# Will this change to a Trainium2 kernel pass its check?

The kernel runs 3 model parts in a row (bertl, olmo1, exaone) on the 8 cores of one Trainium2 chip. It is written with Tile and Bass and kept as a source tree under src/, which a build step joins into one file. The check builds it, runs it in the instruction-level simulator with the race detector on, and compares the outputs with a reference. The source before the change passes.

## The change

~~~diff
--- a/src/bertl/ffn.py
+++ b/src/bertl/ffn.py
@@ -1,26 +1,31 @@
 from src.bertl.config import A, B, CHUNKS
 from src.common.base import ACT, P
 from src.common.order import end
-def up(k, name):
+def up(k, name, chunk):
     nc, t, g = k.nc, k.t, A if name == "A" else B
     made, done = k.pe[0], k.ac[0]
     hid, n, blocks = t[f"b_hid{name}"], 8 * g.tok, g.width // P
-    tiles = [[(q * blocks + b, f"b_xg{chunk}", (b % 2) * P + q * g.tok) for b in range(2 * i, 2 * i + 2) for q in range(g.parts)] for i, chunk in enumerate(CHUNKS[name])]
-    order = [(j, x) for x in tiles[0] for j in range(4)] if len(tiles) > 1 else []
-    order += [(j, x) for j in range(4) for x in tiles[-1]]
-    left = [8] * 4
-    with k.section(f"b_up{name}") as ends:
-        for i, (j, (kt, xg, at)) in enumerate(order):
-            ins = nc.tensor.matmul(k.bank[j][:, 0:n], t["b_wup"][:, kt, j::4], t[xg][:, :, at : at + g.tok], start=left[j] == 8, stop=left[j] == 1)
-            left[j] -= 1
-            if name == "A" and not i:
-                k.pe[1].up(ins)
-            if not left[j]:
+    xg, last = t[f"b_xg{name}{chunk}"], chunk == len(CHUNKS[name]) - 1
+    tiles = [(q * blocks + 2 * chunk + b, b * P + q * g.tok) for b in range(2) for q in range(g.parts)]
+    def step(j, i):
+        kt, at = tiles[i]
+        return nc.tensor.matmul(k.bank[j][:, 0:n], t["b_wup"][:, kt, j::4], xg[:, :, at : at + g.tok], start=not chunk and not i, stop=last and i == len(tiles) - 1)
+    with k.section(f"b_up{name}{chunk}") as ends:
+        if last:
+            for j in range(4):
+                for i in range(len(tiles)):
+                    ins = step(j, i)
                 made.up(ins)
                 nc.scalar.wait_ge(made.sem, j + 1)
                 done.up(nc.scalar.activation(hid[:, j, :], k.bank[j][:, 0:n], ACT.Gelu_apprx_tanh, bias=t["b_bup"][:, j : j + 1], scale=1.0))
-        end(ends, made, *(t[f"b_xg{chunk}"] for chunk in CHUNKS[name]), t["b_wup"])
-        end(ends, done, hid, t["b_bup"], *k.bank[0:4])
+            end(ends, done, hid, t["b_bup"], *k.bank[0:4])
+        else:
+            made.up(step(0, 0))
+            for i, j in [(i, j) for i in range(len(tiles)) for j in range(4)][1:]:
+                ins = step(j, i)
+            made.up(ins)
+            end(ends, made, *k.bank[0:4])
+        end(ends, made, xg, t["b_wup"])
 def down(k, name):
     nc, t, g = k.nc, k.t, A if name == "A" else B
     made, by_ve, by_ac = k.pe[1], k.ve[0], k.ac[1]
--- a/src/bertl/out.py
+++ b/src/bertl/out.py
@@ -2,25 +2,28 @@
 from src.common import rows, vectors
 from src.common.order import end
 BANKS = {"A": (0, 1, 2, 7), "B": (6, 4, 5)}
-def project(k):
+def residual(k):
     nc, t, made = k.nc, k.t, k.pe[0]
-    with k.section("b_project") as ends:
+    with k.section("b_residual") as ends:
         for name, g in GROUPS:
             bank, own = k.bank[BANKS[name][0]], slice(0, 64) if name == "A" else slice(64, 96)
             for q in range(g.parts):
                 nc.tensor.matmul(bank[q * g.tok : (q + 1) * g.tok, 0 : g.width], t["ident"][own, own], t["b_xo"][own, q * g.width : (q + 1) * g.width], start=True, stop=False, skip_group_check=True)
-            vectors.add(k, bank, t[f"b_vec{name}"][:, VECTORS.index("b_o"), :], g.parts, g.width)
+            made.up(vectors.add(k, bank, t[f"b_vec{name}"][:, VECTORS.index("b_o"), :], g.parts, g.width))
+            end(ends, made, bank, t[f"b_vec{name}"], t[f"sel{g.parts}"])
+        end(ends, made, t["b_xo"], t["ident"])
+def project(k):
+    nc, t, made = k.nc, k.t, k.pe[0]
+    with k.section("b_project") as ends:
         for name, g in GROUPS:
             col = 0 if name == "A" else 64
             bank = k.bank[BANKS[name][0]]
             for r in range(8):
                 for q in range(g.parts):
                     ins = nc.tensor.matmul(bank[q * g.tok : (q + 1) * g.tok, 0 : g.width], t["b_got"][:, r, col : col + g.tok], t[f"b_wo{r // 2}"][:, r % 2, q * g.width : (q + 1) * g.width], start=False, stop=r == 7, skip_group_check=True)
-                if not r and name == "A":
-                    k.pe[1].up(ins)
             made.up(ins)
-            end(ends, made, bank, t[f"b_vec{name}"], t[f"sel{g.parts}"])
-        end(ends, made, t["b_got"], t["b_xo"], t["ident"], *(t[f"b_wo{i}"] for i in range(4)))
+            end(ends, made, bank)
+        end(ends, made, t["b_got"], *(t[f"b_wo{i}"] for i in range(4)))
 def spread(k, names):
     jobs = [(k.t[f"b_{v}{n}"], k.t[f"b_vec{n}"], k.t[f"b_vec{n}"][:, VECTORS.index(v), :], g.parts) for v in names for n, g in GROUPS]
     vectors.spread(k, "b_spread" + names[0], jobs, (4, 5))
--- a/src/olmo1/close.py
+++ b/src/olmo1/close.py
@@ -2,20 +2,20 @@
 from src.common.order import after, end
 def target(k, name, half):
     return k.t[f"o_allB{half}"][:, 0, :] if name == "B" else k.t["o_y1A"][:]
-def run(k, name, half):
+def run(k, name, halves):
     nc, t = k.nc, k.t
     pe, ve = k.pe[3], k.ve[3]
-    bank, src = k.bank[7 if name == "A" else 4], t[f"o_yg{half}"][:].rearrange("p r (b c) -> p r b c", c=32)
-    part = slice(64 * half, 64 * half + 64)
-    with k.section(f"o_close{name}{half}") as ends:
+    bank = k.bank[7 if name == "A" else 4]
+    src = [t[f"o_yg{h}"][:].rearrange("p r (b c) -> p r b c", c=32) for h in range(2)]
+    part = slice(64 * halves[0], 64 * halves[-1] + 64)
+    with k.section(f"o_close{name}{halves[0]}") as ends:
         for b in range(4):
             for r in range(8):
-                for q in range(2):
-                    to = bank[64 * half + q * 32 : 64 * half + q * 32 + 32, b * P : (b + 1) * P]
-                    ins = nc.tensor.matmul(to, src[:, r, 4 * q + b, :], t["ident"][:], start=r == 0, stop=r == 7)
+                for q in range(2 * halves[0], 2 * halves[-1] + 2):
+                    ins = nc.tensor.matmul(bank[q * 32 : q * 32 + 32, b * P : (b + 1) * P], src[q // 2][:, r, (4 * q + b) % 8, :], t["ident"][:], start=r == 0, stop=r == 7)
         pe.up(ins)
         after(nc.vector, pe)
-        ve.up(nc.vector.tensor_tensor(target(k, name, half)[part, :], bank[part, :], t[f"o_x1{name}"][part, :], ALU.add))
-        end(ends, pe, t[f"o_yg{half}"], t["ident"])
-        end(ends, ve, t[f"o_allB{half}" if name == "B" else "o_y1A"], bank, t[f"o_x1{name}"])
+        ve.up(nc.vector.tensor_tensor(target(k, name, halves[0])[part, :], bank[part, :], t[f"o_x1{name}"][part, :], ALU.add))
+        end(ends, pe, *(t[f"o_yg{h}"] for h in halves), t["ident"])
+        end(ends, ve, t[f"o_allB{halves[0]}" if name == "B" else "o_y1A"], bank, t[f"o_x1{name}"])
 
--- a/src/olmo1/ffn.py
+++ b/src/olmo1/ffn.py
@@ -10,15 +10,18 @@
         for i in range(8):
             ins = step(k, name, n, j, bank, chunk, i)
     return ins
+def gates_begin(k, name):
+    made = k.pe[1]
+    with k.section(f"o_gates{name}0") as ends:
+        made.up(step(k, name, "g", 0, k.bank[0], 0, 0))
+        for i, j in [(i, j) for i in range(8) for j in range(4)][1:]:
+            ins = step(k, name, "g", j, k.bank[j], 0, i)
+        made.up(ins)
+        end(ends, made, *(k.t[f"o_wg{i}"] for i in range(0, 8, 2)), k.t[f"o_hg{name}0"], *k.bank[0:4])
 def gates(k, name):
     nc, t = k.nc, k.t
     made, acted = k.pe[0], k.ac[0]
-    with k.section(f"o_gates{name}") as ends:
-        for i in range(8):
-            for j in range(4):
-                ins = step(k, name, "g", j, k.bank[j], 0, i)
-                if not i and not j:
-                    k.pe[1].up(ins)
+    with k.section(f"o_gates{name}1") as ends:
         for j in range(8):
             if j >= 4:
                 nc.tensor.wait_ge(acted.sem, j - 3)
--- a/src/olmo1/fold.py
+++ b/src/olmo1/fold.py
@@ -2,7 +2,7 @@
 from src.common.order import end
 def run(k, n):
     nc, t = k.nc, k.t
-    raw, col = t[f"o_raw{n}"], 256 * "qkv".index(n)
+    raw, out = t[f"o_raw{n}"], t[f"o_wf{n}"]
     half, whole = k.ac[2], k.ve[2]
     with k.section(f"o_fold{n}") as ends:
         for u in range(8):
@@ -11,6 +11,6 @@
                 nc.scalar.wait_ge(whole.sem, u - 3)
             half.up(nc.scalar.activation(tmp, raw[:, u, :], ACT.Copy, scale=t["cols"][:, u : u + 1]))
             nc.vector.wait_ge(half.sem, u + 1)
-            whole.up(nc.vector.scalar_tensor_tensor(t["o_wf"][:, u, col : col + 256], raw[:, 8 + u, :], t["cols"][:, 8 + u : 9 + u], tmp, ALU.mult, ALU.add))
-        end(ends, whole, raw, t["o_wf"], t["o_fold"], t["cols"])
+            whole.up(nc.vector.scalar_tensor_tensor(out[:, u, :], raw[:, 8 + u, :], t["cols"][:, 8 + u : 9 + u], tmp, ALU.mult, ALU.add))
+        end(ends, whole, raw, out, t["o_fold"], t["cols"])
 
--- a/src/olmo1/plan.py
+++ b/src/olmo1/plan.py
@@ -3,7 +3,7 @@
 def table():
     raw = (("q", 119, "b_up", "b_close"), ("k", 139, "b_up", "b_close"), ("v", 131, "b_close", "o_enter"))
     rows = [(f"o_raw{n}", at * KB, (P, 16, 256), BF, first, last) for n, at, first, last in raw]
-    rows += [("o_wf", 163 * KB, (P, 8, 768), BF, "b_out", "o_qkv"), ("o_fold", 127 * KB, (P, 4, 256), F32, "b_out", "o_enter")]
+    rows += [*((f"o_wf{n}", (163 + 4 * i) * KB, (P, 8, 256), BF, "b_out", "o_qkv") for i, n in enumerate("qkv")), ("o_fold", 127 * KB, (P, 4, 256), F32, "b_out", "o_enter")]
     rows += [(f"o_cs{i}", (179 + i) * KB, (P, 4, P), BF, "start", "b_flip") for i in range(2)]
     rows += [("vecs", 181 * KB, (48, P), BF, "start", "b_flip"), ("cols", 205 * KB + 512, (P, 48), F32, "b_flip", "end")]
     rows += [("o_cst", 193 * KB, (P, 2, 512), BF, "b_flip", "o_qkv")]
--- a/src/olmo1/qkv.py
+++ b/src/olmo1/qkv.py
@@ -7,7 +7,7 @@
     made, swapped, valued, _ = k.pe
     raw, out_v = k.ac[0], k.ac[1]
     first, turned = k.ve[0], k.ve[1]
-    wf, cst = t["o_wf"], t["o_cst"]
+    cst = t["o_cst"]
     rope = t["o_rope"]
     qbank, sbank, vbank = [k.bank[i] for i in (0, 1, 4, 5)], [k.bank[i] for i in (6, 7)], [k.bank[i] for i in (2, 3)]
     with k.section("o_qkv") as ends:
@@ -15,16 +15,15 @@
             return [(4 * q + 2 * chunk + b, b * 128 + q * 64) for b in range(2) for q in range(2)]
         def project(u, chunk):
             h, n = TURNED[u]
-            col = (0 if n == "q" else 256) + 128 * h
             for i, (kt, at) in enumerate(tiles(chunk)):
-                ins = nc.tensor.matmul(qbank[u][:], wf[:, kt, col : col + 128], t[f"o_ng{chunk}"][:, :, at : at + 64], start=not chunk and not i, stop=bool(chunk) and i == 3)
+                ins = nc.tensor.matmul(qbank[u][:], t[f"o_wf{n}"][:, kt, 128 * h : 128 * h + 128], t[f"o_ng{chunk}"][:, :, at : at + 64], start=not chunk and not i, stop=bool(chunk) and i == 3)
             return ins
         def values(i, chunk):
             for r in range(4):
                 part = slice(r % 2 * 64, r % 2 * 64 + 64)
                 for j, (kt, at) in enumerate(tiles(chunk)):
                     first = not chunk and not j and r < 2
-                    ins = nc.tensor.matmul(vbank[i][part, r // 2 * 256 : r // 2 * 256 + 256], t[f"o_ng{chunk}"][:, 4 * i + r, at : at + 64], wf[:, kt, 512:768], start=first, stop=bool(chunk) and j == 3, skip_group_check=True)
+                    ins = nc.tensor.matmul(vbank[i][part, r // 2 * 256 : r // 2 * 256 + 256], t[f"o_ng{chunk}"][:, 4 * i + r, at : at + 64], t["o_wfv"][:, kt, :], start=first, stop=bool(chunk) and j == 3, skip_group_check=True)
             return ins
         def swap(u):
             nc.tensor.wait_ge(raw.sem, u + 1)
@@ -67,7 +66,7 @@
             k.ve[2].up(second)
             nc.vector.wait_ge(k.ve[2].sem, u + 1)
             turned.up(nc.vector.tensor_tensor(t[f"o_{n}{h}"][:], rope[:, 2, :], rope[:, 3, :], ALU.add))
-        end(ends, swapped, t["o_ng0"], t["o_ng1"], wf, t["swap"])
+        end(ends, swapped, t["o_ng0"], t["o_ng1"], *(t[f"o_wf{n}"] for n in "qkv"), t["swap"])
         end(ends, raw, *qbank)
         end(ends, out_v, t["o_v"], *vbank)
         end(ends, turned, rope, cst, *sbank, *(t[f"o_{n}{h}"] for h, n in TURNED))
--- a/src/schedule.py
+++ b/src/schedule.py
@@ -30,11 +30,11 @@
     bridge(k, 7, 14)
     b_flip.run(k)
     b_attend.run(k)
-    o_tables.run(k)
-    bridge(k, 7, 10)
     with meeting(k, [t["b_got"]]) as m:
         scatter(m, 0, t["b_got"][:], t["b_mix"][:])
     b_out.spread(k, ("g_a", "b_a"))
+    b_out.residual(k)
+    bridge(k, 7, 8)
     b_out.project(k)
     with meeting(k, [t[f"b_xg{c}"] for c in ("A0", "A1", "B0")]) as m:
         for i, (n, g) in enumerate(GROUPS):
@@ -43,14 +43,16 @@
                 gather(m, 2 * i + j, t[f"b_xg{c}"][:], t[f"b_x1t{c}"][:])
             if n == "A":
                 b_out.spread(k, ("g_m", "b_m"))
-                bridge(k, 3, 14)
-                o_loads.projections(k, "qk", gate=(k.pe[1], 1))
+                o_tables.run(k)
+                bridge(k, 3, 10)
+                o_loads.projections(k, "qk", gate=(k.pe[0], 1))
                 o_loads.output(k, 0, 4)
-                b_ffn.up(k, "A")
+                b_ffn.up(k, n, 0)
+        b_ffn.up(k, "A", 1)
     with meeting(k, [t["b_ygA"], t["b_ygB"]]) as m:
         for i, n in enumerate("AB"):
             if i:
-                b_ffn.up(k, n)
+                b_ffn.up(k, n, 0)
             b_ffn.down(k, n)
             scatter(m, i, t[f"b_yg{n}"][:], t[f"b_yp{n}"][:])
             o_fold.run(k, "qk"[i])
@@ -61,9 +63,9 @@
         o_enter.run(k)
         for c in range(2):
             gather(m, c, t[f"o_ng{c}"][:], t[f"o_nt{c}"][:])
+    o_fold.run(k, "v")
     b_close.run(k, "B")
     o_enter.residual(k)
-    o_fold.run(k, "v")
     bridge(k, 7, 8)
 def olmo1(k):
     t = k.t
@@ -88,12 +90,13 @@
             for c in range(2):
                 gather(m, 2 * i + c, t[f"o_hg{n}{c}"][:], t[f"o_ht{n}{c}"][:])
             if n == "A":
+                o_loads.hidden(k, "g", (1, 3, 5, 7), gate=(k.pe[0], 1), piece=512)
                 e_keys.run(k)
-                o_loads.hidden(k, "g", (1, 3, 5, 7), gate=(k.pe[1], 1))
-                o_loads.hidden(k, "u", range(8))
+                o_loads.hidden(k, "u", range(8), gate=(k.pe[1], 1))
                 o_loads.down(k)
                 e_loads.queries(k)
-                o_ffn.gates(k, "A")
+                o_ffn.gates_begin(k, n)
+    o_ffn.gates(k, "A")
     o_ffn.ups(k, "A")
     for n, g in GROUPS:
         store_y0(k, g, 256 if n == "A" else 0, t[f"b_y0{n}"], y0[n])
@@ -123,29 +126,28 @@
 def group_b(k):
     t = k.t
     e_loads.small(k)
-    o_ffn.gate_up(k, "B", 0, 4)
-    o_close.run(k, "A", 0)
-    o_close.run(k, "A", 1)
+    o_ffn.gate_up(k, "B", 0, 3)
+    o_close.run(k, "A", (0, 1))
     with meeting(k, [t["e_xg"]], "e") as m:
         e_qkv.enter(k)
         gather(m, 0, t["e_xg"][:], t["e_xs"][:])
     e_loads.past(k, "v", gate=(k.pe[0], 1))
     e_loads.tiles(k, "e_wo", "exaone_w_o")
-    o_ffn.gate_up(k, "B", 4, 7)
+    o_ffn.gate_up(k, "B", 3, 6)
     e_qkv.run(k)
-    o_ffn.gate_up(k, "B", 7, 10)
+    o_ffn.gate_up(k, "B", 6, 10)
     e_attend.turn(k)
     e_attend.scores(k)
     e_loads.tiles(k, "e_wg", "exaone_w_gate")
     e_loads.up(k, 0, 3)
-    o_ffn.gate_up(k, "B", 10, 14)
+    o_ffn.gate_up(k, "B", 10, 13)
     e_attend.flip(k)
     e_attend.mix(k)
     e_loads.up(k, 3, 4)
     with meeting(k, [t["e_parts0"]], "e") as m:
         e_out.partial(k, "a", "e_wo", 2, "e_mT")
         gather(m, 0, t["e_parts0"][:], t["e_part"][:])
-    o_ffn.gate_up(k, "B", 14, 16)
+    o_ffn.gate_up(k, "B", 13, 16)
     with meeting(k, [t["o_allA"]], "first_A") as m:
         send_rows(k, m, 0)
     e_loads.tiles(k, "e_wd", "exaone_w_down", gate=(k.pe[3], 1))
@@ -164,7 +166,7 @@
         gather(m, 0, t["e_parts1"][:], t["e_part"][:])
     with meeting(k, [t["o_yg1"]]) as m:
         o_ffn.down(k, "B", 10, 14)
-        o_close.run(k, "B", 0)
+        o_close.run(k, "B", (0,))
         o_ffn.down(k, "B", 14, 16)
         scatter(m, 0, t["o_yg1"][:], t["o_yp1"][:])
     with meeting(k, [t["o_allB0"], t["o_allB1"]], "first_B") as m:
@@ -172,7 +174,7 @@
         store_rows(k, "B", (0, 1))
         e_out.total(k, "m", "e_parts1")
         e_out.add_norm(k, "m", 32)
-        o_close.run(k, "B", 1)
+        o_close.run(k, "B", (1,))
         send_rows(k, m, 1, 1)
     e_close.run(k)
     k.stores.put(k.outs[2][:, :], t["e_row"][:].rearrange("i h p c -> i (h p c)"))
~~~

## Review

This look asks which files src holds, so that the section helper and the semaphore class can be located.

~~~text
$ wc -l src/*
    1 src/NAME
  146 src/bertl/attend.py
   29 src/bertl/close.py
    8 src/bertl/config.py
   46 src/bertl/ffn.py
   25 src/bertl/flip.py
   25 src/bertl/loads.py
   42 src/bertl/out.py
   38 src/bertl/plan.py
  206 src/build.py
   23 src/common/arena.py
   10 src/common/base.py
   49 src/common/consts.py
   15 src/common/exchange.py
   20 src/common/first.py
   31 src/common/order.py
   49 src/common/rows.py
   48 src/common/softmax.py
   19 src/common/stream.py
   18 src/common/vectors.py
   11 src/common/warm.py
   91 src/exaone/attend.py
   15 src/exaone/close.py
    2 src/exaone/config.py
   22 src/exaone/ffn.py
   25 src/exaone/keys.py
   18 src/exaone/loads.py
   54 src/exaone/out.py
   24 src/exaone/plan.py
   56 src/exaone/qkv.py
   22 src/main.py
   68 src/olmo1/attend.py
   20 src/olmo1/close.py
    4 src/olmo1/config.py
   26 src/olmo1/enter.py
  101 src/olmo1/ffn.py
   15 src/olmo1/fold.py
   24 src/olmo1/loads.py
   38 src/olmo1/out.py
   41 src/olmo1/plan.py
   75 src/olmo1/qkv.py
   21 src/olmo1/tables.py
  179 src/schedule.py
 1800 total
~~~

The list shows 42 Python files and src/NAME, with src/schedule.py at 179 lines and src/common/order.py as a likely home of ordering. This look asks in which order the schedule runs its sections and what surrounds the changed calls.

~~~text
$ cat -n src/schedule.py | sed -n '1,80p'
1	from src.bertl import attend as b_attend, close as b_close, ffn as b_ffn, flip as b_flip, loads as b_loads, out as b_out
2	from src.bertl import plan as b_plan
3	from src.bertl.config import CHUNKS, GROUPS
4	from src.common import consts
5	from src.common.base import BF
6	from src.common.exchange import gather, meeting, scatter
7	from src.common.first import Stores, to_first
8	from src.common.warm import bridge
9	from src.exaone import attend as e_attend, close as e_close, ffn as e_ffn, keys as e_keys, loads as e_loads, out as e_out
10	from src.exaone import plan as e_plan, qkv as e_qkv
11	from src.olmo1 import attend as o_attend, close as o_close, enter as o_enter, ffn as o_ffn, fold as o_fold, loads as o_loads, out as o_out
12	from src.olmo1 import plan as o_plan, qkv as o_qkv, tables as o_tables
13	LIFE = ["start", "b_flip", "b_qkv", "b_attend", "b_out", "b_up", "b_down", "b_close", "o_enter", "o_qkv", "o_attend", "o_out", "e_keys"]
14	LIFE += ["o_ffnA", "o_closeA", "e_qkv", "e_attend", "e_flip", "e_mix", "o_upB", "e_out", "e_norm", "e_ffn", "o_downB", "o_closeB", "e_close", "end"]
15	def place(k, arena):
16	    for table in (consts.table("start", "end"), b_plan.table(), o_plan.table(), e_plan.table()):
17	        arena.place(table, LIFE)
18	def run(k):
19	    k.stores = Stores(k)
20	    bertl(k)
21	    olmo1(k)
22	    group_b(k)
23	def bertl(k):
24	    t = k.t
25	    b_loads.first(k)
26	    consts.make(k.nc, t)
27	    b_loads.vectors(k)
28	    o_loads.first(k)
29	    b_loads.second(k, gate=(k.pe[2], 2))
30	    bridge(k, 7, 14)
31	    b_flip.run(k)
32	    b_attend.run(k)
33	    o_tables.run(k)
34	    bridge(k, 7, 10)
35	    with meeting(k, [t["b_got"]]) as m:
36	        scatter(m, 0, t["b_got"][:], t["b_mix"][:])
37	    b_out.spread(k, ("g_a", "b_a"))
38	    b_out.project(k)
39	    with meeting(k, [t[f"b_xg{c}"] for c in ("A0", "A1", "B0")]) as m:
40	        for i, (n, g) in enumerate(GROUPS):
41	            b_out.norm(k, n, g)
42	            for j, c in enumerate(CHUNKS[n]):
43	                gather(m, 2 * i + j, t[f"b_xg{c}"][:], t[f"b_x1t{c}"][:])
44	            if n == "A":
45	                b_out.spread(k, ("g_m", "b_m"))
46	                bridge(k, 3, 14)
47	                o_loads.projections(k, "qk", gate=(k.pe[1], 1))
48	                o_loads.output(k, 0, 4)
49	                b_ffn.up(k, "A")
50	    with meeting(k, [t["b_ygA"], t["b_ygB"]]) as m:
51	        for i, n in enumerate("AB"):
52	            if i:
53	                b_ffn.up(k, n)
54	            b_ffn.down(k, n)
55	            scatter(m, i, t[f"b_yg{n}"][:], t[f"b_yp{n}"][:])
56	            o_fold.run(k, "qk"[i])
57	    o_loads.projections(k, "v", gate=(k.pe[1], 1))
58	    o_loads.output(k, 4, 5)
59	    b_close.run(k, "A")
60	    with meeting(k, [t["o_ng0"], t["o_ng1"]]) as m:
61	        o_enter.run(k)
62	        for c in range(2):
63	            gather(m, c, t[f"o_ng{c}"][:], t[f"o_nt{c}"][:])
64	    b_close.run(k, "B")
65	    o_enter.residual(k)
66	    o_fold.run(k, "v")
67	    bridge(k, 7, 8)
68	def olmo1(k):
69	    t = k.t
70	    o_loads.gain(k)
71	    o_loads.output(k, 5, 16, gate=(k.pe[3], 1))
72	    o_loads.hidden(k, "g", (0, 2, 4, 6), piece=512)
73	    o_qkv.run(k)
74	    y0 = {n: k.nc.dram_tensor(f"y0{n}", [8, 128, g.width], BF) for n, g in GROUPS}
75	    with meeting(k, list(y0.values()), "first0") as m:
76	        for i, n in enumerate("AB"):
77	            to_first(k, m, i, y0[n][:, :, :], lambda r: [(y0[n][r, :, :], t[f"b_y0{n}"][:])])
78	    o_attend.run(k)
79	    with meeting(k, [t["o_got"]]) as m:
80	        scatter(m, 0, t["o_got"][:].rearrange("p r h c -> p r (h c)"), t["o_mix"][:].rearrange("p s h c -> p s (h c)"))
~~~

The list shows src/schedule.py continuing to line 179. This look asks which sections lines 81 to 160 of the schedule run, and where bridges and meetings lie among them.

~~~text
$ cat -n src/schedule.py | sed -n '81,160p'
81	    o_out.spread(k)
82	    bridge(k, 7, 12)
83	    e_loads.past(k, "k", gate=(k.pe[1], 1))
84	    o_out.project(k)
85	    with meeting(k, [t[f"o_hg{n}{c}"] for n in "AB" for c in range(2)]) as m:
86	        for i, n in enumerate("AB"):
87	            o_out.norm(k, n)
88	            for c in range(2):
89	                gather(m, 2 * i + c, t[f"o_hg{n}{c}"][:], t[f"o_ht{n}{c}"][:])
90	            if n == "A":
91	                e_keys.run(k)
92	                o_loads.hidden(k, "g", (1, 3, 5, 7), gate=(k.pe[1], 1))
93	                o_loads.hidden(k, "u", range(8))
94	                o_loads.down(k)
95	                e_loads.queries(k)
96	                o_ffn.gates(k, "A")
97	    o_ffn.ups(k, "A")
98	    for n, g in GROUPS:
99	        store_y0(k, g, 256 if n == "A" else 0, t[f"b_y0{n}"], y0[n])
100	    with meeting(k, [t["o_yg0"], t["o_yg1"]]) as m:
101	        for c in range(2):
102	            o_ffn.down(k, "A", 8 * c, 8 * c + 8)
103	            scatter(m, c, t[f"o_yg{c}"][:], t[f"o_yp{c}"][:])
104	def store_y0(k, g, at, own, others):
105	    for q in range(g.parts):
106	        part, col = slice(q * g.tok, (q + 1) * g.tok), slice(q * g.width, (q + 1) * g.width)
107	        k.stores.put(k.outs[0][at : at + g.tok, col], own[part, :])
108	        rest = k.outs[0][at + g.tok : at + 8 * g.tok, col].rearrange("(r i) c -> r i c", i=g.tok)
109	        k.stores.put(rest, others[1:8, part, :])
110	def send_rows(k, m, i, half=None):
111	    name, part = ("o_allA", slice(0, 128)) if half is None else (f"o_allB{half}", slice(64 * half, 64 * half + 64))
112	    to, src = k.t[name], o_close.target(k, "A" if half is None else "B", half)
113	    to_first(k, m, i, to[:], lambda r: [(to[part, r, :], src[part, :])])
114	def store_rows(k, name, quarters):
115	    for q in quarters:
116	        part = slice(32 * q, 32 * q + 32)
117	        dst = k.outs[1][:, q * 512 : q * 512 + 512].rearrange("(r n i) c -> n i r c", n=2, i=32)["AB".index(name)]
118	        if name == "A":
119	            k.stores.put(dst[:, 0, :], k.t["o_y1A"][part, :])
120	            k.stores.put(dst[:, 1:8, :], k.t["o_allA"][part, 1:8, :])
121	        else:
122	            k.stores.put(dst, k.t[f"o_allB{q // 2}"][part, :, :])
123	def group_b(k):
124	    t = k.t
125	    e_loads.small(k)
126	    o_ffn.gate_up(k, "B", 0, 4)
127	    o_close.run(k, "A", 0)
128	    o_close.run(k, "A", 1)
129	    with meeting(k, [t["e_xg"]], "e") as m:
130	        e_qkv.enter(k)
131	        gather(m, 0, t["e_xg"][:], t["e_xs"][:])
132	    e_loads.past(k, "v", gate=(k.pe[0], 1))
133	    e_loads.tiles(k, "e_wo", "exaone_w_o")
134	    o_ffn.gate_up(k, "B", 4, 7)
135	    e_qkv.run(k)
136	    o_ffn.gate_up(k, "B", 7, 10)
137	    e_attend.turn(k)
138	    e_attend.scores(k)
139	    e_loads.tiles(k, "e_wg", "exaone_w_gate")
140	    e_loads.up(k, 0, 3)
141	    o_ffn.gate_up(k, "B", 10, 14)
142	    e_attend.flip(k)
143	    e_attend.mix(k)
144	    e_loads.up(k, 3, 4)
145	    with meeting(k, [t["e_parts0"]], "e") as m:
146	        e_out.partial(k, "a", "e_wo", 2, "e_mT")
147	        gather(m, 0, t["e_parts0"][:], t["e_part"][:])
148	    o_ffn.gate_up(k, "B", 14, 16)
149	    with meeting(k, [t["o_allA"]], "first_A") as m:
150	        send_rows(k, m, 0)
151	    e_loads.tiles(k, "e_wd", "exaone_w_down", gate=(k.pe[3], 1))
152	    store_rows(k, "A", range(4))
153	    with meeting(k, [t["o_yg0"]]) as m:
154	        o_ffn.down(k, "B", 0, 3)
155	        e_out.total(k, "a", "e_parts0")
156	        o_ffn.down(k, "B", 3, 5)
157	        e_out.add_norm(k, "a", 16)
158	        o_ffn.down(k, "B", 5, 8)
159	        scatter(m, 0, t["o_yg0"][:], t["o_yp0"][:])
160	    e_ffn.run(k)
~~~

The list shows src/common/order.py at 31 lines. This look asks what the functions end and after do, and what object k.pe and k.ac hold.

~~~text
$ cat -n src/common/order.py | sed -n '1,31p'
1	from contextlib import contextmanager
2	class Count:
3	    def __init__(self, tc, name):
4	        self.sem, self.n, self.past = tc.alloc_semaphore(name), 0, 0
5	    def up(self, ins, by=1):
6	        ins.then_inc(self.sem, by)
7	        self.n += by
8	        return self.n
9	class Kit:
10	    def __init__(self, tc, ins, outs):
11	        self.tc, self.nc, self.ins, self.outs = tc, tc.nc, ins, outs
12	        for name, n in (("pe", 4), ("ac", 4), ("ve", 5), ("po", 3)):
13	            setattr(self, name, [Count(tc, f"{name}{i}") for i in range(n)])
14	        self.counts = [*self.pe, *self.ac, *self.ve, *self.po]
15	        self.t = {}
16	    @contextmanager
17	    def section(self, name):
18	        for c in self.counts:
19	            c.past, c.n = c.past + c.n, 0
20	        ends, done = [], {}
21	        with self.tc.tile_critical(name=name, done=done):
22	            yield ends
23	            for c in self.counts:
24	                if c.n:
25	                    done[c.sem, c.n] = []
26	            for c, n, tensors in ends:
27	                done.setdefault((c.sem, n), []).extend(x[:] for x in tensors)
28	def end(ends, count, *tensors, at=None):
29	    ends.append((count, count.n if at is None else at, tensors))
30	def after(engine, count):
31	    engine.wait_ge(count.sem, count.n)
~~~

The change moves the gates of the q/k load and of the odd o_wg load from k.pe[1] to k.pe[0]. This look asks how src/common/stream.py turns a gate pair of count and value into waits on its queue.

~~~text
$ cat -n src/common/stream.py | sed -n '1,19p'
1	RING = 24
2	class Stream:
3	    def __init__(self, k):
4	        self.k, self.i = k, 0
5	        self.sems = [k.tc.alloc_semaphore(f"load{i}") for i in range(RING)]
6	    def feed(self, name, loads, queue=None, gate=None, piece=65536):
7	        nc = self.k.nc
8	        queue = queue or nc.sync
9	        for i in range(0, len(loads), RING):
10	            done = {}
11	            with self.k.tc.tile_critical(name=f"{name}{i}", done=done):
12	                if gate and not i:
13	                    queue.wait_ge(gate[0].sem, gate[0].past + gate[0].n + gate[1])
14	                for tensor, parts in loads[i : i + RING]:
15	                    sem = self.sems[self.i % RING]
16	                    self.i += 1
17	                    for dst, src in parts:
18	                        queue.dma_start(out=dst, in_=src, max_dma_last_dim=piece).then_inc(sem, 16)
19	                    done[sem, 16 * len(parts)] = [tensor[:]]
~~~

o_tables.run moves behind the spread of g_m. This look asks which engines, banks and tiles src/olmo1/tables.py uses, among them the tile cols that the fold reads.

~~~text
$ cat -n src/olmo1/tables.py | sed -n '1,21p'
1	from src.common.base import ALU, BF, P
2	from src.common.order import end
3	def run(k):
4	    nc, t = k.nc, k.t
5	    pe, ve = k.pe[0], k.ve[0]
6	    cst = t["o_cst"]
7	    with k.section("o_tables") as ends:
8	        bank, other = k.bank[6][:].bitcast(BF), k.bank[7][:].bitcast(BF)
9	        for i in range(2):
10	            for b in range(4):
11	                ins = nc.tensor.transpose(bank[:, (4 * i + b) * P : (4 * i + b + 1) * P], t[f"o_cs{i}"][:, b, :], t["ident"][:])
12	        pe.up(ins)
13	        pe.up(nc.tensor.transpose(other[:, 0:48], t["vecs"][:], t["ident"][0:48, 0:48]))
14	        nc.vector.wait_ge(pe.sem, 1)
15	        nc.vector.tensor_copy(cst[:, 0, :], bank[:, 0:512])
16	        nc.vector.tensor_scalar(cst[0:64, 1, :], bank[0:64, 512:1024], -1.0, None, ALU.mult)
17	        ve.up(nc.vector.tensor_copy(cst[64:128, 1, :], bank[64:128, 512:1024]))
18	        nc.vector.wait_ge(pe.sem, 2)
19	        ve.up(nc.vector.tensor_copy(t["cols"][:], other[:, 0:48]))
20	        end(ends, pe, t["o_cs0"], t["o_cs1"], t["vecs"], t["ident"])
21	        end(ends, ve, cst, t["cols"], k.bank[6], k.bank[7])
~~~

The change splits project into residual and project and records new ends. This look asks what src/bertl/out.py does in its norm and spread sections and which banks and counts they use.

~~~text
$ cat -n src/bertl/out.py | sed -n '1,42p'
1	from src.bertl.config import CHUNKS, EPS, GROUPS, VECTORS
2	from src.common import rows, vectors
3	from src.common.order import end
4	BANKS = {"A": (0, 1, 2, 7), "B": (6, 4, 5)}
5	def project(k):
6	    nc, t, made = k.nc, k.t, k.pe[0]
7	    with k.section("b_project") as ends:
8	        for name, g in GROUPS:
9	            bank, own = k.bank[BANKS[name][0]], slice(0, 64) if name == "A" else slice(64, 96)
10	            for q in range(g.parts):
11	                nc.tensor.matmul(bank[q * g.tok : (q + 1) * g.tok, 0 : g.width], t["ident"][own, own], t["b_xo"][own, q * g.width : (q + 1) * g.width], start=True, stop=False, skip_group_check=True)
12	            vectors.add(k, bank, t[f"b_vec{name}"][:, VECTORS.index("b_o"), :], g.parts, g.width)
13	        for name, g in GROUPS:
14	            col = 0 if name == "A" else 64
15	            bank = k.bank[BANKS[name][0]]
16	            for r in range(8):
17	                for q in range(g.parts):
18	                    ins = nc.tensor.matmul(bank[q * g.tok : (q + 1) * g.tok, 0 : g.width], t["b_got"][:, r, col : col + g.tok], t[f"b_wo{r // 2}"][:, r % 2, q * g.width : (q + 1) * g.width], start=False, stop=r == 7, skip_group_check=True)
19	                if not r and name == "A":
20	                    k.pe[1].up(ins)
21	            made.up(ins)
22	            end(ends, made, bank, t[f"b_vec{name}"], t[f"sel{g.parts}"])
23	        end(ends, made, t["b_got"], t["b_xo"], t["ident"], *(t[f"b_wo{i}"] for i in range(4)))
24	def spread(k, names):
25	    jobs = [(k.t[f"b_{v}{n}"], k.t[f"b_vec{n}"], k.t[f"b_vec{n}"][:, VECTORS.index(v), :], g.parts) for v in names for n, g in GROUPS]
26	    vectors.spread(k, "b_spread" + names[0], jobs, (4, 5))
27	def norm(k, name, g):
28	    nc, t = k.nc, k.t
29	    ve, pe = k.ve[3], k.pe[3]
30	    bank, sbank, *flips = (k.bank[i] for i in BANKS[name])
31	    z, x1, tmp = (t[f"b_{n}{name}"] for n in ("z", "x1", "st"))
32	    with k.section(f"b_norm{name}") as ends:
33	        rowz = bank[:, 0 : g.width]
34	        mean, rstd = rows.stats(k, rowz, g, tmp[:], sbank, EPS)
35	        rows.apply(k, x1[:], rowz, mean, rstd, t[f"b_g_a{name}"][:], t[f"b_b_a{name}"][:], z[:])
36	        outs = [t[f"b_x1t{n}"] for n in CHUNKS[name]]
37	        rows.flip(k, outs, x1[:], flips, g.width)
38	        for i, out in enumerate(reversed(outs)):
39	            end(ends, ve, out, at=ve.n - i)
40	        end(ends, ve, z, x1, tmp, bank, sbank, *flips, t[f"b_g_a{name}"], t[f"b_b_a{name}"], t["eps5"])
41	        end(ends, pe, t["ident"], t[g.mean])
42	        end(ends, k.po[2], t["half"])
~~~

BANKS puts group B's projection in bank 6 and o_tables writes banks 6 and 7; moved between b_project and norm B, it opens an overwrite. This look asks whether rows.stats and apply in src/common/rows.py read bank 6 directly.

~~~text
$ cat -n src/common/rows.py | sed -n '1,49p'
1	from dataclasses import dataclass
2	from src.common.base import ALU
3	from src.common.order import after
4	@dataclass(frozen=True)
5	class Group:
6	    tok: int
7	    parts: int
8	    width: int
9	    @property
10	    def mean(self):
11	        return f"mean{self.parts}"
12	def stats(k, z, g, tmp, bank, eps):
13	    nc, t, ve, pe, po = k.nc, k.t, k.ve[3], k.pe[3], k.po[2]
14	    st, mv, m, r = tmp[:, 0:6], tmp[:, 6:8], tmp[:, 8:10], tmp[:, 10:11]
15	    ve.up(nc.vector.bn_stats(st, z))
16	    after(nc.vector, ve)
17	    ve.up(nc.vector.bn_aggr(mv, st))
18	    after(nc.vector, ve)
19	    ve.up(nc.vector.scalar_tensor_tensor(mv[:, 1:2], mv[:, 0:1], mv[:, 0:1], mv[:, 1:2], ALU.mult, ALU.add))
20	    after(nc.tensor, ve)
21	    pe.up(nc.tensor.matmul(bank[:, 0:2], t[g.mean][:], mv, start=True, stop=True))
22	    after(nc.vector, pe)
23	    ve.up(nc.vector.tensor_tensor(m, bank[:, 0:2], t[eps][:], ALU.add))
24	    after(nc.vector, ve)
25	    ve.up(nc.vector.scalar_tensor_tensor(r, m[:, 0:1], m[:, 0:1], m[:, 1:2], ALU.mult, ALU.subtract, reverse1=True))
26	    after(nc.gpsimd, ve)
27	    po.up(nc.gpsimd.tensor_tensor(r, r, t["half"][:], ALU.pow))
28	    return m[:, 0:1], r
29	def apply(k, out, z, mean, rstd, gain, bias, scratch):
30	    nc, ve = k.nc, k.ve[3]
31	    ve.up(nc.vector.scalar_tensor_tensor(scratch, z, mean, gain, ALU.subtract, ALU.mult))
32	    after(nc.vector, ve)
33	    after(nc.vector, k.po[2])
34	    if bias is None:
35	        ve.up(nc.vector.tensor_scalar(out, scratch, rstd, None, ALU.mult))
36	    else:
37	        ve.up(nc.vector.scalar_tensor_tensor(out, scratch, rstd, bias, ALU.mult, ALU.add))
38	def flip(k, outs, src, banks, width):
39	    nc, t, ve, pe = k.nc, k.t, k.ve[3], k.pe[3]
40	    n = width // len(outs)
41	    after(nc.tensor, ve)
42	    for i, (out, bank) in enumerate(zip(outs, banks)):
43	        to = bank[:].bitcast(src.dtype)
44	        for at in range(0, n, 128):
45	            ins = nc.tensor.transpose(to[:, at : at + 128], src[:, i * n + at : i * n + at + 128], t["ident"][:])
46	        pe.up(ins)
47	    for i, (out, bank) in enumerate(zip(outs, banks)):
48	        nc.vector.wait_ge(pe.sem, pe.n - len(outs) + 1 + i)
49	        ve.up(nc.vector.tensor_copy(out[:], bank[:].bitcast(src.dtype)[:, 0:n]))
~~~

gates_begin leaves open sums in banks 0 to 3 while o_out.norm B runs; a bank could be shared. This look asks which banks and counts src/olmo1/out.py uses in project, norm and spread.

~~~text
$ cat -n src/olmo1/out.py | sed -n '1,38p'
1	from src.common import rows, vectors
2	from src.common.order import after, end
3	from src.olmo1.config import EPS, G
4	BANKS = {"A": (0, 1, 2, 5), "B": (6, 4, 7, 5)}
5	def project(k):
6	    nc, t, made = k.nc, k.t, k.pe[0]
7	    with k.section("o_project") as ends:
8	        for name in "AB":
9	            nc.tensor.matmul(k.bank[BANKS[name][0]][:], t["ident"][:], t[f"o_yd{name}"][:], start=True, stop=False, skip_group_check=True)
10	        for name, col in (("A", 0), ("B", 32)):
11	            bank = k.bank[BANKS[name][0]]
12	            for i in range(16):
13	                h, r = divmod(i, 8)
14	                for q in range(4):
15	                    ins = nc.tensor.matmul(bank[q * 32 : q * 32 + 32, :], t["o_got"][:, r, h, col : col + 32], t[f"o_wo{2 * r + h}"][:, q * 512 : q * 512 + 512], start=False, stop=i == 15, skip_group_check=True)
16	                if not i and name == "A":
17	                    k.pe[1].up(ins)
18	            made.up(ins)
19	            end(ends, made, bank, t[f"o_yd{name}"])
20	        end(ends, made, t["o_got"], t["ident"], *(t[f"o_wo{i}"] for i in range(16)))
21	def spread(k):
22	    vectors.spread(k, "o_spread", [(k.t["o_gm"], k.t["o_vec"], k.t["o_vec"][:], G.parts)], (7,))
23	def norm(k, name):
24	    nc, t = k.nc, k.t
25	    ve, pe, kept = k.ve[3], k.pe[3], k.ac[3]
26	    bank, sbank, *flips = (k.bank[i] for i in BANKS[name])
27	    x1, h2, tmp = (t[f"o_{n}{name}"] for n in ("x1", "h2", "st"))
28	    with k.section(f"o_norm{name}") as ends:
29	        mean, rstd = rows.stats(k, bank[:], G, tmp[:], sbank, EPS)
30	        rows.apply(k, h2[:], bank[:], mean, rstd, t["o_gm"][:], None, t["o_u"][:])
31	        after(nc.scalar, ve)
32	        kept.up(nc.scalar.copy(x1[:], bank[:]))
33	        rows.flip(k, [t[f"o_ht{name}0"], t[f"o_ht{name}1"]], h2[:], flips, 512)
34	        end(ends, ve, t[f"o_ht{name}0"], at=ve.n - 1)
35	        end(ends, ve, h2, tmp, t[f"o_ht{name}1"], sbank, *flips, t["o_u"], t["o_gm"], t["eps6"])
36	        end(ends, kept, x1, bank)
37	        end(ends, pe, t["ident"], t["mean4"])
38	        end(ends, k.po[2], t["half"])
~~~

The load of o_wg odd tiles now waits for pe[0] plus one, ahead of e_keys.run. This look asks whether src/exaone/keys.py increments pe[0], and which banks and loads it needs.

~~~text
$ cat -n src/exaone/keys.py | sed -n '1,25p'
1	from src.common.base import BF, P
2	from src.common.order import end
3	def run(k):
4	    nc, t = k.nc, k.t
5	    flipped, by_ve, by_ac = k.pe[0], k.ve[0], k.ac[0]
6	    banks = [k.bank[i] for i in (7, 3, 4, 5)]
7	    with k.section("e_keys") as ends:
8	        for u in range(8):
9	            bank = banks[u % 4][:].bitcast(BF)
10	            if u >= 4:
11	                nc.tensor.wait_ge((by_ac if u % 2 else by_ve).sem, u // 2 - 1)
12	            for i in range(8):
13	                src = t[f"e_kp{u // 2}"][:, 2 * (u % 2) + i // 4, 2 * (i % 4) : 2 * (i % 4) + 2, :].rearrange("p c e -> p (c e)")
14	                ins = nc.tensor.transpose(bank[:, i * P : (i + 1) * P], src, t["ident"][:])
15	            flipped.up(ins)
16	            out = t[f"e_kT{u // 2}"][:, 2 * (u % 2) : 2 * (u % 2) + 2, :].rearrange("p b s -> p (b s)")
17	            if u % 2:
18	                nc.scalar.wait_ge(flipped.sem, u + 1)
19	                by_ac.up(nc.scalar.copy(out, bank))
20	            else:
21	                nc.vector.wait_ge(flipped.sem, u + 1)
22	                by_ve.up(nc.vector.tensor_copy(out, bank))
23	        end(ends, flipped, *(t[f"e_kp{i}"] for i in range(4)), t["ident"])
24	        end(ends, by_ve, *(t[f"e_kT{i}"] for i in range(4)), *banks)
25	        end(ends, by_ac, *(t[f"e_kT{i}"] for i in range(4)), *banks)
~~~

Bank 6 is read directly: stats and apply take rowz, and b_norm B names bank 6. This look asks whether GROUPS in src/bertl/config.py runs A before B, with what CHUNKS and widths.

~~~text
$ cat -n src/bertl/config.py | sed -n '1,8p'
1	from src.common.rows import Group
2	T, D, BLOCK, HID = 768, 1024, 384, 512
3	EPS = "eps5"
4	A, B = Group(64, 2, 512), Group(32, 4, 256)
5	GROUPS = (("A", A), ("B", B))
6	VECTORS = ("b_o", "b_down", "g_a", "b_a", "g_m", "b_m")
7	SPREAD = VECTORS[2:]
8	CHUNKS = {"A": ("A0", "A1"), "B": ("B0",)}
~~~

GROUPS runs A, then B, so o_tables falls before norm B. Does the check show wrong values from bank 6, as the lines suggest?

## Verdict

1. The change moves o_tables.run from before b_project into the A pass of the GROUPS loop, after b_norm A and before b_norm B (config.py 5).
2. Bank 6: out.py line 4 gives group B bank 6; b_project accumulates there, and b_norm B reads it (lines 30 to 35; rows.py 15, 31). tables.py lines 8 to 11 write bank 6 with eight transposes of 128 bf16 columns, which is the whole 512-word bank. Before, the start=True matmul of project came after o_tables. Now Tile orders o_tables behind b_project and b_norm B behind o_tables, so there is no race, but B is normalized from cosine bits. These are likely finite, so no NaN.
3. Gates: the q/k load waits for pe[0] in up A 0. The odd o_wg load waits for pe[0] in e_keys (keys.py 15), ahead of gates. The o_wu load waits for pe[1] in gates_begin, which reads even o_wg tiles. No cycle was found.
4. Open sums: banks 0 to 3 against b_norm B's 6, 4, 5 and o_norm B's 6, 4, 7, 5; e_keys precedes gates_begin.
5. Step 2 decides: wrong values.

Forecast: wrong values.

## The check

~~~text
tile_stack_bertl_olmo1_exaone.py: 41 modules, 1648 lines
Relative error of output 0 in the simulator: 7.799e-01
Relative error of output 1 in the simulator: 6.203e-03
Relative error of output 2 in the simulator: 9.223e-03
E   AssertionError: relative error 7.799377e-01 > 2e-2 in output 0
E   assert 0.7799377227815002 < 0.02
1 failed
~~~

## Finding the cause

The check failed on output 0 with relative error 0.780, outputs 1 and 2 being within 0.02, which agrees with group B normalizing overwritten sums. Does output 0 come within 0.02 when o_tables writes bank 1 instead of bank 6, at its new place in the schedule?

The message names output 0, the BERT result, with relative error 7.799e-01 against 2e-2. b_project leaves group B's sum in bank 6 (BANKS in src/bertl/out.py line 4). The change puts o_tables.run in the n == "A" branch of the GROUPS loop in src/schedule.py, so it runs between b_norm A and b_norm B. There src/olmo1/tables.py lines 8 to 11 transpose the cosine and sine tables into all of bank 6; then b_norm B reads bank 6 in rows.stats and rows.apply. Every wait is in place, but the contents are wrong. Bank 1 is b_norm A's statistics bank, finished by then, and b_norm B uses banks 6, 4 and 5. The next user of bank 1 read there is b_ffn.up for A, which waits for the end of o_tables.

~~~diff
--- a/src/olmo1/tables.py
+++ b/src/olmo1/tables.py
@@ -5,7 +5,7 @@
     pe, ve = k.pe[0], k.ve[0]
     cst = t["o_cst"]
     with k.section("o_tables") as ends:
-        bank, other = k.bank[6][:].bitcast(BF), k.bank[7][:].bitcast(BF)
+        bank, other = k.bank[1][:].bitcast(BF), k.bank[7][:].bitcast(BF)
         for i in range(2):
             for b in range(4):
                 ins = nc.tensor.transpose(bank[:, (4 * i + b) * P : (4 * i + b + 1) * P], t[f"o_cs{i}"][:, b, :], t["ident"][:])
@@ -18,5 +18,5 @@
         nc.vector.wait_ge(pe.sem, 2)
         ve.up(nc.vector.tensor_copy(t["cols"][:], other[:, 0:48]))
         end(ends, pe, t["o_cs0"], t["o_cs1"], t["vecs"], t["ident"])
-        end(ends, ve, cst, t["cols"], k.bank[6], k.bank[7])
+        end(ends, ve, cst, t["cols"], k.bank[1], k.bank[7])
 
~~~

The check likely passes: group B's sum stays in bank 6 until b_norm B has read it, so output 0 likely falls below 0.02, and outputs 1 and 2 likely stay near 0.006 and 0.009. No new cycle is expected, since the vector copies of o_tables precede b_ffn.up.

~~~text
tile_stack_bertl_olmo1_exaone.py: 41 modules, 1648 lines
Relative error of output 0 in the simulator: 3.507e-03
Relative error of output 1 in the simulator: 6.203e-03
Relative error of output 2 in the simulator: 9.223e-03
1 passed
~~~

The fix was run again with one part left out at a time (lines of the changed kernel):
- src/olmo1/tables.py:8: needed; without it: E   concourse._compat.FailWithoutRetryException: tile_critical(done=...) section critical_1010_o_tables (traced at src/common/order.py:21): no instruction of the body reads or writes bank1: name an ac
- src/olmo1/tables.py:21: needed; without it: E   concourse._compat.FailWithoutRetryException: tile_critical(done=...) section critical_1010_o_tables (traced at src/common/order.py:21): no instruction of the body reads or writes bank6: name an ac

## Why

The change moves o_tables.run in src/schedule.py into the A pass of the GROUPS loop, between b_norm A and b_norm B. By BANKS in src/bertl/out.py, b_project leaves group B's sum in bank 6, which b_norm B reads; in between, the transposes in src/olmo1/tables.py overwrite it. The changed kernel gave relative error 7.799e-01 in output 0, with outputs 1 and 2 within 2e-2. Replacing bank 6 with bank 1 in tables.py, and nothing else, brought output 0 to 3.507e-03, and the check passed. The runs do not print the contents of bank 6.

In the failing version o_tables wrote bank 6 between b_project and b_norm B; in the two versions that passed it ran before b_project or wrote bank 1 in place of bank 6.

Read before the verdict: src/schedule.py:1-80, src/schedule.py:81-160, src/common/order.py:1-31, src/common/stream.py:1-19, src/olmo1/tables.py:1-21, src/bertl/out.py:1-42, src/common/rows.py:1-49, src/olmo1/out.py:1-38, src/exaone/keys.py:1-25, src/bertl/config.py:1-8.
